# Will this change to a Trainium2 kernel pass its check?

The kernel runs 3 model parts in a row (gemma, jetmoe, whisper) on the 8 cores of one Trainium2 chip. It is written with Tile and Bass and kept as a source tree under src/, which a build step joins into one file. The check builds it, runs it in the instruction-level simulator with the race detector on, and compares the outputs with a reference. The source before the change passes.

## The change

~~~diff
--- a/src/gemma/order.py
+++ b/src/gemma/order.py
@@ -159,12 +159,13 @@
         if t == 2:
             send_residual(k, 3)
         if t == 3:
+            finish(k, 0)
             finish(k, 1)
             k.ex_out.release(k.x1)
         yield
         run(products[t], 1)
-        if t > 1:
-            finish(k, 2 * t - 4)
+        if t == 3:
+            finish(k, 2)
         run(products[t])
     yield
     share(k, 3, "z")
--- a/src/jetmoe/order.py
+++ b/src/jetmoe/order.py
@@ -50,7 +50,6 @@
         pick_mine(k)
         weigh_rows(k)
     else:
-        sum_squares(k, 0)
         overflow_flag(k)
         weigh_turn(k)
         load_slots_in_use(k)
@@ -60,11 +59,12 @@
     transpose_half(k, b, 1, "scalar")
     gather_tile(k, b)
 def last_tiles(k):
-    sum_squares(k, 1)
-    norm_scales(k, 0)
+    sum_squares(k, 0)
     gather_tile(k, 2)
     transpose_half(k, 2, 0, "vector")
     transpose_half(k, 2, 1, "scalar")
+    sum_squares(k, 1)
+    norm_scales(k, 0)
     gather_tile(k, 3)
     for b in (2, 3):
         sum_squares(k, b)
--- a/src/schedule.py
+++ b/src/schedule.py
@@ -31,7 +31,6 @@
             jetmoe.load_routed(j, 1)
         else:
             jetmoe.route(j, t)
-    gemma.store(g, 0)
     run(tail, 1)
     jetmoe.tile_ahead(j, 0, between=lambda: run(tail, 1))
     jetmoe.tile_ahead(j, 1)
@@ -40,7 +39,7 @@
     jetmoe.last_tiles(j)
     run(tail)
     jetmoe.connect(j)
-    for t in (1, 2, 3):
+    for t in range(4):
         gemma.store(g, t)
     jetmoe.load_shared_down(j)
     jetmoe.load_routed(j, 3)
~~~

## Review

The change moves gemma.finish and gemma.store, and sum_squares and norm_scales in jetmoe. The first question is which files make up src/ and where they lie.

~~~text
$ wc -l src/*
     1 src/NAME
   206 src/build.py
    54 src/common/arena.py
    22 src/common/base.py
    51 src/common/constants.py
    27 src/common/evacuate.py
   119 src/common/exchange.py
    10 src/common/handover.py
    45 src/common/matmul.py
    66 src/common/norms.py
     8 src/common/ordering.py
    31 src/common/peers.py
    72 src/common/plan.py
    26 src/common/program.py
    39 src/common/sections.py
     9 src/common/softmax.py
    35 src/common/steps.py
    95 src/common/stream.py
    41 src/gemma/attention.py
    20 src/gemma/config.py
    54 src/gemma/loads.py
    74 src/gemma/mlp.py
    29 src/gemma/norm.py
    33 src/gemma/oproj.py
   176 src/gemma/order.py
    31 src/gemma/plan.py
    66 src/gemma/qkv.py
    38 src/jetmoe/combine.py
    56 src/jetmoe/config.py
    56 src/jetmoe/dispatch.py
    89 src/jetmoe/down.py
   118 src/jetmoe/fallback.py
    33 src/jetmoe/loads.py
   131 src/jetmoe/order.py
    69 src/jetmoe/owners.py
    50 src/jetmoe/plan.py
    65 src/jetmoe/route.py
    93 src/jetmoe/routed.py
    66 src/jetmoe/shared.py
    11 src/main.py
    57 src/schedule.py
    25 src/whisper/config.py
    90 src/whisper/cross_attn.py
   100 src/whisper/cross_kv.py
    53 src/whisper/cross_query.py
    55 src/whisper/loads.py
   121 src/whisper/mlp.py
   177 src/whisper/order.py
    18 src/whisper/plan.py
    65 src/whisper/project.py
    94 src/whisper/self_attn.py
    84 src/whisper/vectors.py
  3254 total
~~~

The listing showed 3254 lines in total, with src/schedule.py at 57 lines and src/gemma/order.py at 176. The question now is in what order src/schedule.py runs the gemma and jetmoe steps around the moved stores.

~~~text
$ cat -n src/schedule.py | sed -n '1,57p'
1	from src.common.steps import run
2	from src.gemma import order as gemma
3	from src.jetmoe import order as jetmoe
4	from src.whisper import order as whisper
5	def run_layers(program):
6	    with program.tc.manual_schedule():
7	        g, j, w = gemma.Gemma(program), jetmoe.Jetmoe(program), whisper.Whisper(program)
8	        gemma.attention(g)
9	        gemma.first_group(g)
10	        gemma_to_jetmoe(g, j)
11	        jetmoe.before_routed(j)
12	        jetmoe.routed(j)
13	        jetmoe_to_whisper(j, w)
14	        whisper.self_attention(w)
15	        whisper.self_output(w)
16	        whisper.cross_attention(w)
17	        whisper.cross_mixing(w)
18	        whisper.cross_output(w, stores=lambda: jetmoe.collected(j))
19	def gemma_to_jetmoe(g, j):
20	    mlp, tail = gemma.other_groups(g), gemma.output(g, first=jetmoe.D)
21	    run(mlp, 1)
22	    jetmoe.begin(j)
23	    run(mlp)
24	    jetmoe.route(j, 0)
25	    run(tail, 1)
26	    jetmoe.prefetch(j, after=g.hidden_sent)
27	    jetmoe.receive(j, gemma.handed(g))
28	    for t in range(3):
29	        run(tail, 1)
30	        if t == 0:
31	            jetmoe.load_routed(j, 1)
32	        else:
33	            jetmoe.route(j, t)
34	    gemma.store(g, 0)
35	    run(tail, 1)
36	    jetmoe.tile_ahead(j, 0, between=lambda: run(tail, 1))
37	    jetmoe.tile_ahead(j, 1)
38	    run(tail, 1)
39	    jetmoe.load_routed(j, 2, after=g.last_finished)
40	    jetmoe.last_tiles(j)
41	    run(tail)
42	    jetmoe.connect(j)
43	    for t in (1, 2, 3):
44	        gemma.store(g, t)
45	    jetmoe.load_shared_down(j)
46	    jetmoe.load_routed(j, 3)
47	def jetmoe_to_whisper(j, w):
48	    head, tail = whisper.prepare(w), jetmoe.combine(j)
49	    run(head, 1)
50	    run(tail, 1)
51	    head.send(j.rows_sent)
52	    run(tail)
53	    run(head)
54	    jetmoe.fallback(j)
55	    whisper.connect(w, jetmoe.handed(j))
56	    jetmoe.open_root(j)
57	    w.drips += jetmoe.collections(j)
~~~

The question is how the function around line 159 orders finish, send_residual, products, and the release of k.x1.

~~~text
$ cat -n src/gemma/order.py | sed -n '97,176p'
97	    load_gate_up(k, 1, k.last_x1T)
98	    keep_warm(k, 4, 5)
99	    residual(k, 2)
100	    share(k, 1, "x")
101	def first_group(k):
102	    k.free("hid0", "hid1", "hid2", "hid3")
103	    k.hid = {(t, g): k.tile(f"hid{t}", f"hid{t}{g}", [P, N_CORES, 3, P]) for t in range(NT) for g in range(NG)}
104	    s = [mlp_scale(k, t) for t in range(NT)]
105	    u = [gate_up(k, 0, t, t) for t in range(NT)]
106	    run(u[0], 1)
107	    share(k, 2, "x")
108	    mlp_input(k, 2)
109	    run(u[0], 1)
110	    residual(k, 3)
111	    play((u[0], 1), (s[0], 1))
112	    share(k, 3, "x")
113	    mlp_input(k, 3)
114	    play((u[1], 1), s[0], u[0], (u[1], 1), (s[1], 1), (u[1], 1), s[1], u[1], (u[2], 3), (s[2], 1))
115	    k.ex.settle()
116	    k.ex_hid = Exchange(k.net, [tile[:] for tile in k.hid.values()], sends=12, lanes=5, stream="hid")
117	    load_gate_up(k, 2, None)
118	    k.free("wo")
119	    load_down(k, [("wo", 8)])
120	    send_hidden(k, 0, 0, 0)
121	    send_hidden(k, 0, 1, 1)
122	    play((u[3], 1), s[2], u[2])
123	    send_hidden(k, 0, 2, 2)
124	    play((u[3], 1), (s[3], 1), (u[3], 1), s[3], u[3])
125	    send_hidden(k, 0, 3, 3)
126	    k.free("w0")
127	    load_down(k, [("w0", 21)])
128	def other_groups(k):
129	    for n in range(NT, NG * NT):
130	        g, t = divmod(n, NT)
131	        if n >= len(k.hid_mine):
132	            k.ex_hid.release(k.hid_mine[n % len(k.hid_mine)])
133	        gate_up_pipeline(k, g, t, n)
134	        send_hidden(k, g, t, n)
135	        if n == 7:
136	            k.free("w1")
137	            load_down(k, [("w1", 7)])
138	            yield
139	def output(k, first):
140	    k.free("w2", "wr")
141	    k.y_mine = [k.tile("w2", f"y_mine{t}", [P, COLS]) for t in range(NT)]
142	    k.y_all = [k.tile("w2", f"y{t}", [P, N_CORES, COLS], at=GEMMA_Y[0] - GEMMA["w2"][0] + t * 2 * D) for t in range(NT)]
143	    k.zg = [k.tile("wr", f"zg{t}", [P, COLS], F32) for t in range(2)]
144	    k.zg += [k.tile("wr", "zg2", [P, COLS], F32, at=0), k.tile("wr", "zg3", [P, COLS])]
145	    k.zg_all = k.tile("wr", "zg_all", [P, N_CORES, COLS])
146	    k.row["z"], k.rows["z"] = (k.tile("wr", n, [P, P], F32) for n in ("row_z", "rows_z"))
147	    k.ex_out = Exchange(k.net, [tile[:] for tile in (*k.y_all, k.rows["z"], k.zg_all)], sends=9, lanes=9, stream="out")
148	    products = [down(k, t) for t in range(NT)]
149	    run(products[0], 1)
150	    k.hidden_sent = next(products[0])
151	    yield
152	    run(products[0])
153	    for t in (1, 2, 3):
154	        run(products[t], 1)
155	        share(k, t - 1, "z")
156	        if t == 1:
157	            k.ex_hid.settle()
158	            k.ex.settle()
159	        if t == 2:
160	            send_residual(k, 3)
161	        if t == 3:
162	            finish(k, 1)
163	            k.ex_out.release(k.x1)
164	        yield
165	        run(products[t], 1)
166	        if t > 1:
167	            finish(k, 2 * t - 4)
168	        run(products[t])
169	    yield
170	    share(k, 3, "z")
171	    send_unscaled(k, 3)
172	    yield
173	    yield from finish_here(k, 3, first)
174	    k.ex_out.settle()
175	def handed(k):
176	    return Handed([tile[:].rearrange("p r c -> p (r c)") for tile in k.y_all])
~~~

src/gemma/order.py lines 143 and 144 place zg2 at offset 0 of region wr, where zg0 lies too; the old loop ran finish of tile 0 inside t equal to 2. What do down, finish and finish_here read and write?

~~~text
$ cat -n src/gemma/mlp.py | sed -n '1,74p'
1	from src.common.base import ACTF, ALU, P, SP, ts
2	from src.common.matmul import accumulate, accumulate_in_parts
3	from src.gemma.config import COLS, D, KD, NG
4	from src.gemma.norm import add_residual, scale, weigh
5	def operands(k, name, g, t, j):
6	    f = P * (3 * g + j)
7	    main = [(k.w_main[name, g][j][:, kk, :], k.h_main[t][:, kk, :]) for kk in range(KD - 2)]
8	    return main + [(k.w_rest[name][:, i, f : f + P], k.h_rest[t][:, i, :]) for i in range(2)]
9	def gate_up(k, g, t, n):
10	    nc = k.nc
11	    names = ("w_gate", "w_up")
12	    ps = {name: k.bank(name, [P, 3, P], turn=n) for name in names}
13	    for j in range(3):
14	        for name in names:
15	            accumulate(nc, ps[name][:, j, :], operands(k, name, g, t, j))
16	        yield
17	    gate, gelu, up = k.gate, k.gelu[n % 2], k.up[n % 2]
18	    r2 = k.r2[:, t : t + 1, :].to_broadcast([P, 3, P])
19	    nc.vector.tensor_tensor(out=gate[:], in0=ps["w_gate"][:], in1=r2, op=ALU.mult)
20	    nc.scalar.activation(out=gelu[:], in_=gate[:], func=ACTF.Gelu_apprx_tanh)
21	    nc.vector.tensor_tensor(out=up[:], in0=ps["w_up"][:], in1=r2, op=ALU.mult)
22	    h = k.hid_mine[n % len(k.hid_mine)]
23	    nc.vector.tensor_tensor(out=h[:], in0=gelu[:], in1=up[:], op=ALU.mult)
24	def gate_up_pipeline(k, g, t, n):
25	    nc, names = k.nc, ("w_gate", "w_up")
26	    ps = {name: k.bank(name + "_piped", [P, 3, P], turn=n) for name in names}
27	    gate, gelu, up, h = k.gate, k.gelu[n % 2], k.up[n % 2], k.hid_mine[n % len(k.hid_mine)]
28	    pe, dve, act = range(3)
29	    read = [*(k.w_all[name, g] for name in names), *k.w_rest.values(), k.h_main[t], k.h_rest[t]]
30	    r2 = k.r2[:, t : t + 1, :].to_broadcast([P, 3, P])
31	    with k.sections.counted(f"gate_up{n}", "step", 3) as s:
32	        multiplied = []
33	        for name in names:
34	            for j in range(3):
35	                last = accumulate(nc, ps[name][:, j, :], operands(k, name, g, t, j))
36	            multiplied.append(s.mark(last, pe, read if multiplied else ()))
37	        s.wait(nc.vector, multiplied[0])
38	        scaled_gate = nc.vector.tensor_tensor(out=gate[:], in0=ps["w_gate"][:], in1=r2, op=ALU.mult)
39	        s.wait(nc.scalar, s.mark(scaled_gate, dve, [ps["w_gate"]]))
40	        activation = nc.scalar.activation(out=gelu[:], in_=gate[:], func=ACTF.Gelu_apprx_tanh)
41	        activated = s.mark(activation, act, [gate])
42	        s.wait(nc.vector, multiplied[1])
43	        scaled_up = nc.vector.tensor_tensor(out=up[:], in0=ps["w_up"][:], in1=r2, op=ALU.mult)
44	        s.wait(nc.vector, activated, s.mark(scaled_up, dve, [ps["w_up"], k.r2]))
45	        hidden = nc.vector.tensor_tensor(out=h[:], in0=gelu[:], in1=up[:], op=ALU.mult)
46	        s.mark(hidden, dve, [gelu, up, h])
47	def send_hidden(k, g, t, n):
48	    k.ex_hid.gather(k.hid[t, g][:], k.hid_mine[n % len(k.hid_mine)][:])
49	ORDER = [(r, g, j) for some in (range(6), (6, 7)) for g in range(NG) for r in some for j in range(3)]
50	SHARE_BEHIND, FINISH_BEHIND = 8, 60
51	def down(k, t):
52	    y = k.bank("y2", [P, COLS], turn=t)
53	    pairs = [(k.hid[t, g][:, r, j, :], k.w_down[9 * r + 3 * g + j]) for r, g, j in ORDER]
54	    yield from accumulate_in_parts(k.nc, y[:], pairs, (SHARE_BEHIND, FINISH_BEHIND))
55	    weigh(k, t, "z", y[:], k.g_m2[:], k.zg[t][:])
56	def finish(k, t):
57	    add_residual(k, t, "z", k.y_mine[t][:], k.zg[t][:], k.x1[:, t, :])
58	    k.ex_out.gather(k.y_all[t][:], k.y_mine[t][:])
59	def send_residual(k, t):
60	    k.ex_out.gather(k.y_all[t][:], k.x1[:, t, :])
61	def send_unscaled(k, t):
62	    k.ex_out.gather(k.zg_all[:], k.zg[t][:])
63	def finish_here(k, t, first):
64	    y, zg = (tile[:].rearrange("p r c -> p (r c)") for tile in (k.y_all[t], k.zg_all))
65	    r = scale(k, t, "z")
66	    for cols in (slice(0, first), slice(first, D)):
67	        k.last_finished = k.nc.vector.scalar_tensor_tensor(
68	            out=y[:, cols], in0=zg[:, cols], scalar=r, in1=y[:, cols], op0=ALU.mult, op1=ALU.add
69	        )
70	        yield
71	def store(k, t):
72	    for _, rank in k.net.peers.arms([SP]):
73	        if not rank:
74	            k.stream.store([(k.out[ts(t, P), :], k.y_all[t][:].rearrange("p r c -> p (r c)"))])
~~~

src/gemma/order.py showed in lines 143 to 145 that zg2 has at=0 in region wr, and src/gemma/mlp.py line 55 writes k.zg[t] at the end of down. How does src/common/arena.py place a tile with and without at, and what does it do when two live tiles share bytes?

~~~text
$ cat -n src/common/arena.py | sed -n '1,54p'
1	from src.common.base import BF16, BYTES, F32, product
2	SBUF_BYTES = 212992
3	N_BANKS = 8
4	BANK_BYTES = 2048
5	def rounded(n, to=32):
6	    return (n + to - 1) // to * to
7	def overlap(a, b):
8	    return a[0] < b[0] + b[1] and b[0] < a[0] + a[1]
9	def check_apart(one, other):
10	    shared = [(a, b) for a in one for b in other if overlap(a, b)]
11	    assert not shared, shared
12	class Arena:
13	    def __init__(self, sbuf, psum):
14	        self.sbuf, self.psum, self.count = sbuf, psum, 0
15	    def place(self, name, shape, dtype, at):
16	        size = product(shape[1:]) * BYTES[dtype]
17	        assert 0 <= at and at + size <= SBUF_BYTES and at % 32 == 0, (name, at, size)
18	        return self.sbuf.tile(list(shape), dtype, name=name, offset=at)
19	    def bank(self, name, shape, dtype, bank):
20	        size = product(shape[1:]) * BYTES[dtype]
21	        assert bank * BANK_BYTES + size <= N_BANKS * BANK_BYTES, (name, bank, size)
22	        self.count += 1
23	        return self.psum.tile(list(shape), dtype, name=f"{name}_{self.count}", offset=bank * BANK_BYTES)
24	class Space:
25	    def __init__(self, arena, layer, regions, banks):
26	        self.arena, self.layer, self.regions, self.banks = arena, layer, regions, banks
27	        ranges = sorted(regions.values())
28	        for n, one in enumerate(ranges):
29	            check_apart([one], ranges[n + 1 :])
30	        assert sum(ranges[-1]) <= SBUF_BYTES, (layer, ranges[-1])
31	        self.used = dict.fromkeys(regions, 0)
32	    def tile(self, region, name, shape, dtype=BF16, at=None):
33	        first, size = self.regions[region]
34	        need = rounded(product(shape[1:]) * BYTES[dtype])
35	        if at is None:
36	            at = self.used[region]
37	            self.used[region] += need
38	        assert at + need <= size, (self.layer, region, name, at, need, size)
39	        return self.arena.place(f"{self.layer}_{name}", shape, dtype, first + at)
40	    def lay(self, owner, region, dtype=BF16, **shapes):
41	        for name, shape in shapes.items():
42	            if isinstance(shape, tuple):
43	                tiles = [self.tile(region, f"{name}{i}", shape[1], dtype) for i in range(shape[0])]
44	            else:
45	                tiles = self.tile(region, name, shape, dtype)
46	            setattr(owner, name, tiles)
47	    def free(self, *regions):
48	        for region in regions:
49	            self.used[region] = 0
50	    def bank(self, role, shape, dtype=F32, turn=0):
51	        banks = role if isinstance(role, int) else self.banks[role]
52	        if not isinstance(banks, int):
53	            banks = banks[turn % len(banks)]
54	        return self.arena.bank(f"{self.layer}_{role}", shape, dtype, banks)
~~~

src/common/arena.py lines 35 to 39 put zg0 at offset 0 of freed region wr, and at=0 puts zg2 on the same bytes; nothing there refuses overlap between tiles. What do the documentation pages say about tiles that share bytes, and which file says it?

~~~text
$ grep -rnE 'overlap|deadlock|released|release' docs
(library or docs, not printed)
~~~

The grep in docs pointed to docs/trainium-docs/programming-models/02-tile.md line 48, where tiles placed with offset= may overlap and the first write of a tile is held until every tile written on those bytes before it has been used for the last time. What exactly happens to an access of the older tile that comes after the first write of the newer one?

~~~text
$ cat -n docs/trainium-docs/programming-models/02-tile.md | sed -n '30,92p'
(library or docs, not printed)
~~~

docs/trainium-docs/programming-models/02-tile.md line 48 says the first write of a tile waits for the last use of tiles that were written on its bytes before; line 62 says the compile stops with a deadlock where one and the same instruction has a tile as input and, as output, a different tile lying on those bytes. Which engines run weigh and add_residual in src/gemma/norm.py, and what do they read?

~~~text
$ cat -n src/gemma/norm.py | sed -n '1,29p'
1	from src.common.base import ALU, F32, P
2	from src.common.matmul import spread_row
3	from src.common.norms import rsqrt_of_shares, share_column, square_sum
4	from src.gemma.config import COLS, EPS, ROOT_D
5	def make_gain(k, name, raw, shape):
6	    gain = k.tile("keep", name, shape, F32)
7	    k.nc.vector.tensor_scalar_add(gain[:], raw, 1.0)
8	    return gain
9	def make_row_gain(k, name, i):
10	    ps = k.bank("gain", [P, COLS], turn=i)
11	    spread_row(k.nc, ps[:], k.g2_raw[:, i, :], k.const)
12	    return make_gain(k, name, ps[:], [P, COLS])
13	def own_squares(k, values, total):
14	    square_sum(k.nc, k.junk[:, 0 : values.shape[1]], values, total, scale=ROOT_D)
15	def share(k, t, n):
16	    i, exchange = "yxz".index(n), k.ex_out if n == "z" else k.ex
17	    rows = k.rows[n][32 * t : 32 * t + 8, :]
18	    row = k.row[n][32 * t : 32 * t + 1, :]
19	    k.last_row = share_column(k, exchange, k.shares[t][:, i : i + 1], row, rows, f"row_{n}", turn=t)
20	def scale(k, t, n):
21	    eight, i = slice(32 * t, 32 * t + 8), "yxz".index(n)
22	    r = k.r[t][:, 2 * i : 2 * i + 2]
23	    return rsqrt_of_shares(k, k.rows[n][eight, :], k.const.ones32[eight, 0:1], r, EPS, f"sum_{n}", turn=t)
24	def weigh(k, t, n, y, gain, out):
25	    i = "yxz".index(n)
26	    own_squares(k, y, k.shares[t][:, i : i + 1])
27	    k.nc.vector.tensor_tensor(out=out, in0=y, in1=gain, op=ALU.mult)
28	def add_residual(k, t, n, out, y, x):
29	    k.nc.vector.scalar_tensor_tensor(out=out, in0=y, scalar=scale(k, t, n), in1=x, op0=ALU.mult, op1=ALU.add)
~~~

src/gemma/norm.py lines 27 and 29 showed weigh and add_residual both issue on nc.vector. What do the files of docs/ say of manual_schedule, and does the order of calls stay the order on an engine?

~~~text
$ grep -rnE manual_schedule docs
(library or docs, not printed)
~~~

src/jetmoe/order.py calls sum_squares, norm_scales, gather_tile and transpose_half in a new order. Which tiles, banks and engines do these four use in src/jetmoe/dispatch.py?

~~~text
$ cat -n src/jetmoe/dispatch.py | sed -n '1,56p'
1	from src.common.base import ALU, BF16, F32, P, ts
2	from src.common.evacuate import copy, scaled_blocks, split_in_two
3	from src.common.matmul import accumulate, turn
4	from src.common.norms import rsqrt_by_power, square_sum
5	from src.jetmoe.config import CAP, D, EPS, ND, PER_BANK, STRIDE, TB
6	def sum_squares(k, b):
7	    if b == 0:
8	        k.ssq = k.tile("early", "ssq", [P, TB], F32)
9	    square_sum(k.nc, k.junk[:], k.x[b][:], k.ssq[:, b : b + 1])
10	def norm_scales(k, u):
11	    if u == 0:
12	        k.mean_square, k.rstd = (k.tile("keep", n, [P, TB], F32) for n in ("mean_square", "rstd"))
13	    two = ts(u, TB // 2)
14	    k.nc.gpsimd.tensor_scalar(k.mean_square[:, two], k.ssq[:, two], 1.0 / D, EPS, ALU.mult, ALU.add)
15	    rsqrt_by_power(k.nc, k.rstd[:, two], k.mean_square[:, two], k.const)
16	def x_blocks(k, b):
17	    return k.x[b][:].rearrange("p (q j) -> p j q", j=ND)
18	def transpose_half(k, b, h, engine):
19	    js, place = ts(h, ND // 2), k.bank((0, 7)[h], [P, ND // 2, P], BF16)
20	    blocks = x_blocks(k, b)[:, js, :]
21	    k.last_turned = turn(
22	        k.nc, [place[:, j, :] for j in range(ND // 2)], [blocks[:, j, :] for j in range(ND // 2)], k.const.ident
23	    )
24	    scaled_blocks(k.nc, engine, k.xT[:, js, ts(b, P)], place[:], k.gT[:, js])
25	def gather_place(k, j):
26	    bank = k.ps[1 + j // PER_BANK]
27	    o = (j % PER_BANK) * STRIDE
28	    return bank[:, o : o + CAP]
29	def gather_tile(k, b):
30	    nc = k.nc
31	    for j in range(ND):
32	        nc.tensor.matmul(
33	            gather_place(k, j), x_blocks(k, b)[:, j, :], k.pick[:, b, :],
34	            start=b == 0 and j % PER_BANK == 0, stop=b == TB - 1, skip_group_check=True,
35	        )
36	def slot_scales_prepare(k):
37	    nc = k.nc
38	    hi = k.tile("keep", "rs_hi", [P, TB])
39	    lo = k.tile("keep", "rs_lo", [P, TB])
40	    split_in_two(nc, hi[:], lo[:], k.rstd[:])
41	    k.rs_wide = k.tile("late", "rs_wide", [P, 2, TB, P])
42	    for n, part in enumerate((hi, lo)):
43	        nc.vector.tensor_copy(k.rs_wide[:, n], part[:].rearrange("p (b o) -> p b o", o=1).to_broadcast([P, TB, P]))
44	def slot_scales(k):
45	    nc, out = k.nc, k.ps[6][:, 2 * STRIDE : 2 * STRIDE + CAP]
46	    accumulate(nc, out, [(k.rs_wide[:, n // TB, n % TB, :], k.pick[:, n % TB, :]) for n in range(2 * TB)])
47	    k.slot_rstd = k.tile("keep", "slot_rstd", [P, CAP], F32)
48	    copy(nc, "vector", k.slot_rstd[:], out)
49	def evacuate_gathered(k, js, signal=None):
50	    nc = k.nc
51	    for j in js:
52	        done = nc.vector.scalar_tensor_tensor(
53	            k.hT[:, j, :], gather_place(k, j), k.gT[:, j : j + 1], k.slot_rstd[:], ALU.mult, ALU.mult
54	        )
55	        if signal is not None:
56	            done.then_inc(signal, 1)
~~~

src/jetmoe/dispatch.py showed ssq allocated in region early inside sum_squares of b 0, and the change moves that allocation later; ssq is taken from region early by a moving cursor. Which lines in src/jetmoe take tiles from region early or free it, so that the cursor could move other tiles?

~~~text
$ grep -rnE '"early"|free\(|\.junk|k\.connect|y_recv|hs_all|x_next' src/jetmoe
src/jetmoe/dispatch.py:8:        k.ssq = k.tile("early", "ssq", [P, TB], F32)
src/jetmoe/dispatch.py:9:    square_sum(k.nc, k.junk[:], k.x[b][:], k.ssq[:, b : b + 1])
src/jetmoe/owners.py:9:        half = k.tile("early", f"{name}_{n}", [prod.shape[0], rows, n // 2], F32)
src/jetmoe/owners.py:15:    both = k.tile("early", "both", [P, 2, E], F32)
src/jetmoe/owners.py:18:    sums = k.tile("early", "sums", [P, 2], F32)
src/jetmoe/owners.py:20:    k.mine_total = k.tile("early", "mine_total", [P, 1])
src/jetmoe/owners.py:22:    k.own_before = k.tile("early", "own_before", [P, OWN])
src/jetmoe/fallback.py:37:        self.x, self.h, self.junk = (tile("x", n, [P, D]) for n in ("x", "h", "junk"))
src/jetmoe/fallback.py:58:    square_sum(nc, s.junk[:], s.x[:], s.ssq[:])
src/jetmoe/fallback.py:114:    dve.tensor_copy(k.x_next[:], first[:, 0 : k.x_next.shape[1]])
src/jetmoe/route.py:9:    k.space.lay(k, "early", lower=[P, P], before=[P, E + 1], pair=[P, OWN])
src/jetmoe/route.py:16:    index = k.tile("early", "index", [P, CAP], I32)
src/jetmoe/route.py:18:    k.iota1 = k.tile("early", "iota1", [P, CAP], F32)
src/jetmoe/route.py:20:    k.space.lay(k, "early", F32, peak=[P, 2 * E - 1], is_mine=[P, E])
src/jetmoe/route.py:26:    k.routed_to = k.tile("early", "mask", [P, TB, E], F32)
src/jetmoe/route.py:28:    run = k.earlier = k.tile("early", "run", [P, TB, E], F32)
src/jetmoe/route.py:33:    k.total = k.tile("early", "total", [P, E])
src/jetmoe/route.py:35:    k.gT = k.tile("early", "gT", [P, ND], F32)
src/jetmoe/route.py:50:    pos = k.tile("early", "pos", [P, TB, E], F32)
src/jetmoe/route.py:54:    k.pos1 = k.tile("early", "pos1", [P, TB, E], F32)
src/jetmoe/route.py:59:    prod = k.tile("early", "prod", [P, TB, E], F32)
src/jetmoe/route.py:61:    mine = k.tile("early", "mine", [P, TB], F32)
src/jetmoe/route.py:63:    k.pick = k.tile("early", "pick", [P, TB, CAP])
src/jetmoe/shared.py:47:        sent.append(k.ex.everyone(k.hs_all[:, js, :], src, announce=False, lane=False, **how))
src/jetmoe/shared.py:52:    pairs = [(k.hs_all[:, j, ts(b, P)], k.wsd[:, j, :]) for j in range(FSJ)]
src/jetmoe/order.py:75:    remote = [k.hs_all[:], k.sx[0:OWN, :], k.x_next[:], *(tile[:] for tile in k.y_recv)]
src/jetmoe/order.py:131:    return Handed([k.x_next[:]])
src/jetmoe/plan.py:15:    k.free("xT", "ws")
src/jetmoe/plan.py:17:    k.free("x")
src/jetmoe/plan.py:25:    k.junk = k.tile("keep", "junk", [P, D], at=KEEP_JUNK)
src/jetmoe/plan.py:26:    lay("early", gates=[P, TB, E])
src/jetmoe/plan.py:28:    lay("hs_all", hs_all=[P, FSJ, T])
src/jetmoe/plan.py:29:    lay("next", x_next=[P, NEXT_D])
src/jetmoe/plan.py:30:    k.y_recv = [k.tile("recv", f"y_recv{i}", [P, 2, batch_width(i)]) for i in batches]
src/jetmoe/routed.py:86:        (p.sent, TB): [k.s_send, k.hs_all, k.wsd],
src/jetmoe/loads.py:16:    k.space.lay(k, "early", gT16=[P, ND], gates_own=[OWN, E])
src/jetmoe/combine.py:9:    return k.ex.scatter(k.y_recv[i][:], k.y_send[i][:], pattern, announce=False, lane=i > 0)
src/jetmoe/combine.py:21:    rows = k.y_recv[in_batch(g)[0]]
src/jetmoe/combine.py:29:    spread_rows(k.ex, k.x_next, k.mine[i][0 : OWN // TB, :], batch_columns(i))
~~~

docs/trainium-docs/programming-models/02-tile.md line 184 says that inside manual_schedule each engine named in engines=, or each engine if that argument is left out, issues in the written order. What do the following lines say happens when that order cannot be satisfied by the waits on tiles?

~~~text
$ cat -n docs/trainium-docs/programming-models/02-tile.md | sed -n '180,215p'
(library or docs, not printed)
~~~

docs/trainium-docs/programming-models/02-tile.md lines 184 and 206 answered that without engines= each engine keeps the written order inside the region, and that the compile stops with a deadlock where an instruction wants a pool slot whose freeing rests solely on one written behind it on that engine. zg2 lies on zg0 (src/gemma/order.py line 144), and the changed loop writes zg2 before finish of tile 0 reads zg0, both on nc.vector. Does the check stop on this cycle?

## Verdict

1. The change moves finish(k, 0) in src/gemma/order.py from turn t = 2 to turn t = 3, moves the store of tile 0 behind connect, and delays sum_squares.
2. Lines 140 to 144 free wr, put zg0 first at cursor 0 (src/common/arena.py lines 35 to 39 and 49) and zg2 at=0 with the same shape and type: the same bytes.
3. Before: in turn 2, finish(k, 0) stood at line 167, ahead of run(products[2]) at line 168, whose weigh writes zg2 (src/gemma/mlp.py line 55). The last read of zg0 preceded that write.
4. Now run(products[2]) ends turn 2, and finish(k, 0) follows in turn 3. src/gemma/norm.py lines 27 and 29 put both the write of zg2 and the read of zg0 on nc.vector. src/schedule.py line 6 keeps the written order. The write needs the last use of zg0, which stands behind it on the same engine: the Tile page names this a deadlock at compile time.
5. ssq: the grep for early shows no allocation in steps that it now passes (overflow_flag, weigh_turn, load_slots_in_use, tile_ahead and load_routed among them), so its place likely stays; both sums still precede norm_scales(k, 0).
6. release(k.x1) still follows send_residual(k, 3). The cycle of step 4 weighs most.

Forecast: deadlock.

## The check

~~~text
tile_stack_gemma_jetmoe_whisper.py: 50 modules, 3099 lines
E   concourse.bass_interp.DeadlockException: Deadlock detected!
E   Tile jetmoe_ring9_2903 (needed by I-13156, InstRemoteWaitInc from src/common/sections.py:27) is waiting for a slot of tag 'offset=73728 bytes=8192 bufs=1 align_bytes=32' of pool 'sbuf' (bufs=1); live tiles on the bytes of that tag's free slots: gemma_hid30_1676, gemma_hid31_1677.
E   Tile gemma_zg2_3539 (needed by I-3870, InstTensorTensor from src/gemma/norm.py:27) is waiting for a slot of tag 'offset=101376 bytes=1152 bufs=1 align_bytes=32' of pool 'sbuf' (bufs=1); all of that tag's slots are held by gemma_zg0_3537.
E   Tile gemma_sum_z_113_3892 (needed by I-3893, InstMatmult from src/common/norms.py:31) is waiting for a slot of tag 'offset=14336 bytes=2048 bufs=1 align_bytes=32' of pool 'psum' (bufs=1); all of that tag's slots are held by gemma_sum_z_112_3885.
E   If the tiles on a line above must be live at the same time, raise bufs= for their tag or give some of them another tag.
E   If tiles on the same bytes must be live at the same time, give one of them other bytes, for example with offset= or a larger ring window.
Core 0 deadlocked waiting for tile slot jetmoe_ring9_2903 (space=SB, bytes=1048576, tag=Some("offset=73728 bytes=8192 bufs=1 align_bytes=32_sbuf_95")) in I-13156
Core 0 deadlocked waiting for tile slot gemma_zg2_3539 (space=SB, bytes=147456, tag=Some("offset=101376 bytes=1152 bufs=1 align_bytes=32_sbuf_95")) in I-3870
Core 0 deadlocked waiting for tile slot gemma_sum_z_113_3892 (space=PSUM, bytes=262144, tag=Some("offset=14336 bytes=2048 bufs=1 align_bytes=32_psum_98")) in I-3893
(cores stuck: [0]; every core's waits and its program are in check.log)
1 failed
~~~

## Finding the cause

The output answered that the build stops: gemma_zg2 (src/gemma/norm.py line 27) waits for gemma_zg0, and sum_z waits behind it on bank 7. A cure that keeps what the change set out to do leaves finish of tile 0 late. How do lanes, arrivals and unread sends work in src/common/exchange.py?

~~~text
$ cat -n src/common/exchange.py | sed -n '1,42p'
1	import concourse.bass as bass
2	from concourse.kernels.custom_comms import collective
3	from src.common.base import ALL, ALU
4	from src.common.peers import Peers
5	RING = 51
6	EVERY_ENGINE = 16
7	class Net:
8	    def __init__(self, tc):
9	        self.tc, self.nc, self.peers, self.opened = tc, tc.nc, Peers(tc), 0
10	    def block(self, buffers, slots, stream):
11	        n = slots if self.opened else RING
12	        self.opened += 1
13	        return self.tc.collective(replica_groups=ALL, shared_outs=list(buffers), sems=n, stream=stream)
14	class Exchange:
15	    def __init__(self, net, buffers, sends, lanes, stream=None, tally=False):
16	        self.tc, self.nc, self.peers = net.tc, net.nc, net.peers
17	        self.block = net.block(buffers, sends + lanes, stream)
18	        self.cc = self.block.__enter__()
19	        slots = list(self.cc.sems)[-(sends + lanes) :]
20	        self.arrivals, self.lanes, self.tally = slots[:sends], slots[sends:], tally
21	        self.unread = []
22	        self.to_root = []
23	        self.at_root = []
24	    def _lane(self, wanted=True):
25	        if not wanted:
26	            return None
27	        lane = self.lanes.pop(0)
28	        self.lanes.append(lane)
29	        while not self.tally and any(u[0] is lane for u in self.unread):
30	            self._settle_oldest()
31	        return lane
32	    def _close(self):
33	        if self.block is not None:
34	            self.block.__exit__(None, None, None)
35	            self.block = None
36	    def _sent(self, lane, count, sources):
37	        self._close()
38	        if lane is not None:
39	            self.unread.append((lane, count, sources))
40	    @property
41	    def last_send(self):
42	        return self.cc.last_trigger
~~~

Region wr holds 9216 bytes (src/common/plan.py line 10), and zg2 would need 1152 of its own. What values have COLS and D, and where does k.sx lie?

~~~text
$ grep -rnE 'COLS =|COLS, |^D = |^D,|N_CORES =|sx\b|KEEP_JUNK =|^P =|, P = ' src
src/jetmoe/config.py:4:D = 2048
src/jetmoe/fallback.py:49:    k.stream.aside(k.nc.gpsimd, [(own[:, :], k.sx[OWN:P, :])])
src/jetmoe/fallback.py:108:        nc.tensor.matmul(ps, k.pair[:], k.sx[:, ts(c, 512)], start=True, stop=True)
src/jetmoe/shared.py:65:    sx = k.sx[0:OWN, :].rearrange("m (r f) -> m r f", r=N_CORES)
src/jetmoe/shared.py:66:    return k.ex.scatter(sx, k.s_send[:], "R (S i) b f -> S (i b) R f", announce=False, lane=False)
src/jetmoe/order.py:75:    remote = [k.hs_all[:], k.sx[0:OWN, :], k.x_next[:], *(tile[:] for tile in k.y_recv)]
src/jetmoe/plan.py:10:KEEP_JUNK = 16384
src/jetmoe/plan.py:22:    lay("keep", sx=[P, D])
src/jetmoe/loads.py:25:        k.stream.aside(k.nc.gpsimd, [(k.sx[OWN + b : P : TB, :], k.x[b][own, :]) for b in range(TB)])
src/jetmoe/combine.py:18:        sx = k.sx[:, at + cols.start : at + cols.stop]
src/jetmoe/combine.py:19:        accumulate(k.nc, k.sums[b][:], [(k.pair[:], sx)], stop=False, skip_group_check=True)
src/whisper/config.py:3:D = 1280
src/gemma/norm.py:4:from src.gemma.config import COLS, EPS, ROOT_D
src/gemma/config.py:4:D = 2304
src/gemma/config.py:7:COLS = D // N_CORES
src/gemma/mlp.py:3:from src.gemma.config import COLS, D, KD, NG
src/gemma/order.py:10:from src.gemma.config import COLS, D, KD, NG, NT
src/gemma/plan.py:3:from src.gemma.config import COLS, D, FC, HD, KD, NT, T
src/gemma/plan.py:19:    lay("keep", F32, sx=[P, NT], sx_eps=[P, NT], ra=[P, NT], r2=[P, NT, P], diag=[P, P], gate=[P, 3, P])
src/gemma/loads.py:4:from src.gemma.config import COLS, KD, NT
src/gemma/loads.py:13:    mine = bass.ds(k.program.rank("scalar") * COLS, COLS)
src/gemma/qkv.py:9:    square_sum(k.nc, k.junk_x[:], k.x[t][:], k.sx[:, t : t + 1], scale=ROOT_D)
src/gemma/qkv.py:12:    k.nc.gpsimd.tensor_scalar_add(k.sx_eps[:, two], k.sx[:, two], EPS)
src/common/base.py:8:P = 128
src/common/base.py:9:N_CORES = 8
~~~

Beside the values of COLS, other users of region wr matter for a new layout. Which lines in src/ place tiles in wr, and what else takes the region by name?

~~~text
$ grep -rnE '"wr"|wr=' src
src/gemma/order.py:140:    k.free("w2", "wr")
src/gemma/order.py:143:    k.zg = [k.tile("wr", f"zg{t}", [P, COLS], F32) for t in range(2)]
src/gemma/order.py:144:    k.zg += [k.tile("wr", "zg2", [P, COLS], F32, at=0), k.tile("wr", "zg3", [P, COLS])]
src/gemma/order.py:145:    k.zg_all = k.tile("wr", "zg_all", [P, N_CORES, COLS])
src/gemma/order.py:146:    k.row["z"], k.rows["z"] = (k.tile("wr", n, [P, P], F32) for n in ("row_z", "rows_z"))
src/gemma/plan.py:25:    k.w_rest = {name: k.tile("wr", f"{name}_rest", [P, 2, FC]) for name in ("w_gate", "w_up")}
src/common/plan.py:10:    "wr": (101376, 9216),
~~~

src/gemma/config.py gives D 2304 and COLS D over 8, and order.py lines 143 to 146 are the wr users after the free. k.sx lies in keep, apart from GEMMA_Y. Exchange settles the oldest sends on release while an unread send still reads the released tile. Does it build and pass when zg2 has bytes of its own and zg3 takes those of zg0?

The build stops with gemma_zg2 waiting for the slot that gemma_zg0 holds: src/gemma/order.py line 144 places zg2 at=0 of wr, the bytes of zg0. The write of zg2 is the tensor_tensor of weigh (src/gemma/norm.py line 27). The change moved finish(k, 0), which reads zg0 through add_residual (line 29), from before run(products[2]) to turn 3, behind that write on nc.vector, and the written order is kept. The slot wait of sum_z 113 follows: it needs bank 7, which sum_z 112 keeps until an add on the held nc.vector. In turn 3, finish(k, 0) still comes before the weigh of zg3, so zg3 can take those bytes, and zg2 the cursor.

~~~diff
--- a/src/gemma/order.py
+++ b/src/gemma/order.py
@@ -141,7 +141,7 @@
     k.y_mine = [k.tile("w2", f"y_mine{t}", [P, COLS]) for t in range(NT)]
     k.y_all = [k.tile("w2", f"y{t}", [P, N_CORES, COLS], at=GEMMA_Y[0] - GEMMA["w2"][0] + t * 2 * D) for t in range(NT)]
     k.zg = [k.tile("wr", f"zg{t}", [P, COLS], F32) for t in range(2)]
-    k.zg += [k.tile("wr", "zg2", [P, COLS], F32, at=0), k.tile("wr", "zg3", [P, COLS])]
+    k.zg += [k.tile("wr", "zg2", [P, COLS], F32), k.tile("wr", "zg3", [P, COLS], at=0)]
     k.zg_all = k.tile("wr", "zg_all", [P, N_CORES, COLS])
     k.row["z"], k.rows["z"] = (k.tile("wr", n, [P, P], F32) for n in ("row_z", "rows_z"))
     k.ex_out = Exchange(k.net, [tile[:] for tile in (*k.y_all, k.rows["z"], k.zg_all)], sends=9, lanes=9, stream="out")
~~~

The kernel likely builds and passes: wr then takes 3 x 1152 for zg0 to zg2, 4608 for zg_all and 2 x 512 for the rows, 9088 of 9216 bytes, and zg3 is written after the last read of zg0. A further cycle of waits, if any, would likely show on the banks of sum_z.

~~~text
tile_stack_gemma_jetmoe_whisper.py: 50 modules, 3099 lines
Relative error of output 0 in the simulator: 7.891e-03
Relative error of output 1 in the simulator: 8.938e-03
Relative error of output 2 in the simulator: 1.001e-02
1 passed
~~~

## Why

In src/gemma/order.py, line 144 put zg2 at offset 0 of region wr, on the bytes of zg0. The change moved finish(k, 0), which reads zg0, from before run(products[2]) to turn 3, behind the weigh that writes zg2. That write and that read both stand on nc.vector (src/gemma/norm.py lines 27 and 29), and the build stopped with gemma_zg2 waiting for the slot held by gemma_zg0. The patch gave zg2 bytes of its own and put zg3 on those of zg0; the kernel then passed with the moved finish, stores and sums in place. The waits of jetmoe_ring9 and sum_z were not tested apart from this.

In these versions, the build stopped when the last read of zg0 was written behind the first write of the other tile on its bytes, both on nc.vector, and the check passed when that read was written ahead.

Read before the verdict: src/schedule.py:1-57, src/gemma/order.py:97-176, src/gemma/mlp.py:1-74, src/common/arena.py:1-54, docs/trainium-docs/programming-models/02-tile.md:30-92, src/gemma/norm.py:1-29, src/jetmoe/dispatch.py:1-56, docs/trainium-docs/programming-models/02-tile.md:180-215.
